# Will this change to a Trainium2 kernel pass its check?

The kernel runs 3 model parts in a row (nemotron, olmoe, olmo) on the 8 cores of one Trainium2 chip. It is written with Tile and Bass and kept as a source tree under src/, which a build step joins into one file. The check builds it, runs it in the instruction-level simulator with the race detector on, and compares the outputs with a reference. The source before the change passes.

## The change

~~~diff
--- a/src/common/stream.py
+++ b/src/common/stream.py
@@ -7,12 +7,9 @@
     source: Any
     part: Any = None
     piece: int | None = None
-    def start(self, queue, rows=slice(None)):
+    def start(self, queue):
         kw = {} if self.piece is None else {"max_dma_last_dim": self.piece}
-        out = self.tile[:] if self.part is None else self.part
-        return queue.dma_start(out=out[rows], in_=self.source[rows], **kw)
-    def cuts(self):
-        return (slice(0, 108), slice(108, 128)) if self.source.shape[0] == 128 else (slice(None),)
+        return queue.dma_start(out=self.tile[:] if self.part is None else self.part, in_=self.source, **kw)
 def cut(area, name, source, sizes, piece=None):
     loads, slices, at = [], [], 0
     for n in sizes:
@@ -29,7 +26,7 @@
         self.tc, self.nc = tc, tc.nc
         self.lanes = [tc.alloc_semaphore(f"lane{k}") for k in range(self.LANES)]
         self.loads, self.last = 0, {}
-    def load(self, name, loads, after=(), spare=True):
+    def load(self, name, loads, after=()):
         done, count = {}, {}
         with self.tc.tile_critical(name=f"load_{name}", done=done) as section:
             for load in loads:
@@ -37,10 +34,8 @@
                 self.loads += 1
                 if before := count.get(lane, 0):
                     self.nc.sync.wait_ge(lane, before)
-                cuts = load.cuts() if spare else (slice(None),)
-                count[lane] = before + 16 * len(cuts)
-                for rows in cuts:
-                    load.start(self.nc.sync, rows).then_inc(lane, 16)
+                count[lane] = before + 16
+                load.start(self.nc.sync).then_inc(lane, 16)
                 done[lane, count[lane]] = [load.tile]
                 self.last[lane] = load.tile
         for one in after:
--- a/src/nemotron/loads.py
+++ b/src/nemotron/loads.py
@@ -32,7 +32,7 @@
 def out_proj(L):
     wo = L.ins["w_o"].rearrange("(r h p) f -> h p r f", r=N_CORES, h=HEADS)
     loads, L.w["w_o"] = zip(*(cut(L.sb.w_o, f"wo{h}", wo[h], [N_CORES]) for h in range(HEADS)))
-    return sum(loads, [])
+    return loads
 def norm2_gains(L):
     names = ("g_m", "b_m")
     L.gb2_rows = [L.sb.work.tile([KT, 128], BF16, f"{name}_rows") for name in names]
@@ -49,11 +49,13 @@
     return loads
 def load_first(L):
     L.w = {"w_up": {}}
-    L.stream.load("n_first", k_q_v(L) + norm2_gains(L) + out_proj(L), spare=False)
+    first = k_q_v(L) + norm2_gains(L)
+    *out, L.last_out = out_proj(L)
+    L.stream.load("n_first", first + sum(out, []))
 def load_between(L, behind):
-    L.stream.load("n_between", sum([up_proj(L, 0, r, r + 2) for r in (0, 2)], []), behind, spare=False)
+    L.stream.load("n_between", L.last_out + up_proj(L, 0, 0, 2), behind)
 def load_second(L, behind):
-    cuts = [(0, r, r + 2) for r in (4, 6)] + [(n, r, r + 2) for n in (1, 2) for r in range(0, N_CORES, 2)]
+    cuts = [(0, r, r + 2) for r in (2, 4, 6)] + [(n, r, r + 2) for n in (1, 2) for r in range(0, N_CORES, 2)]
     loads = sum([up_proj(L, *one) for one in cuts] + [down_proj(L, g) for g in range(2)], [])
     L.stream.load("n_second", loads, behind)
 
--- a/src/olmo/finish.py
+++ b/src/olmo/finish.py
@@ -2,8 +2,8 @@
 from src.common.norms import inverse_sqrt
 from src.common.pe import keep_warm
 from src.common.routes import COLLECT_ENGINES
-from src.olmo.config import B, D, NL, ROW, ROWS2
-TRANSFERS = 4
+from src.olmo.config import B, D, NL, Q, ROW, ROWS2
+TRANSFERS = 3 + Q
 WARM_Z = 12
 def finish(L):
     L.d_mine = L.sb.mlp.tile([B, ROW], F32, "d_mine")
@@ -22,9 +22,10 @@
 def first_residual_rows(L):
     L.x1n = L.sb.rows.tile([128, 4, NL], BF16, "x1n")
     L.nc.gpsimd.memset(L.x1n[32:64], 0.0)
-    for n in range(2):
-        half = L.x1[:, 1024 * n : 1024 * (n + 1)].rearrange("b (r n) -> b r n", r=4)
-        L.nc.vector.tensor_copy(L.x1n[64 * n : 64 * n + B], half)
+    for q, x1 in enumerate(L.x1):
+        n, first = q // 2, 2 * (q % 2)
+        out = L.x1n[64 * n : 64 * n + B, first : first + 2]
+        L.nc.vector.tensor_copy(out, x1[:].rearrange("b (r n) -> b r n", r=2))
 def sum_partials(L):
     nc = L.nc
     tiles = [L.ps("sum", [128, 128]) for _ in range(2)]
--- a/src/olmo/mlp.py
+++ b/src/olmo/mlp.py
@@ -3,8 +3,9 @@
 from src.common.exchange import COLUMNS
 from src.common.order import relay
 from src.common.pe import copy_by, in_banks, transposed
-from src.olmo.config import B, D, DC, FH, HC
+from src.olmo.config import B, D, DC, FH, HC, Q
 from src.olmo.loads import units
+from src.olmo.project import transpose_x1
 def mlp(L):
     nc, tile = L.nc, L.sb.mlp.tile
     L.hid = [tile([B, HC], BF16, f"o_hid{k}") for k in range(2)]
@@ -13,7 +14,11 @@
     L.sg = L.sb.rows.tile([B, 2, HC], F32, "sg")
     silu_table(nc)
     L.ps_gu = [L.ps("gu", [128, HC]) for _ in range(2)]
-    gate_up(L, 0, range(DC))
+    for q in range(Q + 1):
+        if q < Q:
+            transpose_x1(L, q)
+        if q:
+            gate_up(L, 0, range(4 * q - 4, 4 * q))
     silu_product(L, 0)
     gate_up(L, 1, range(DC // 2))
     transpose_hidden(L, 0)
--- a/src/olmo/project.py
+++ b/src/olmo/project.py
@@ -1,5 +1,5 @@
 from src.common.base import ACT, ALU, BF16, F32
-from src.common.exchange import TOKEN_ROWS
+from src.common.exchange import STACK, TOKEN_ROWS
 from src.common.norms import inverse_sqrt, square_sum
 from src.common.pe import accumulate, copy_by, in_banks, keep_warm, transposed
 from src.olmo.config import B, D, DC, HL, MINE, Q
@@ -14,7 +14,6 @@
     keep_warm(L, WARM_PARTS)
     first_residual(L)
     keep_warm(L, WARM_X1)
-    transpose_x1(L)
 def partial_rows(L):
     nc = L.nc
     part = L.sb.mlp.tile([B, D], BF16, "o_part")
@@ -50,11 +49,12 @@
     inverse_sqrt(nc, r[:], total[:], L.eps, 1.0 / D)
     mine = tile([128, 512], BF16, "x1_mine")
     nc.vector.scalar_tensor_tensor(mine[:], scaled[:], r[:], L.ps_own[:], ALU.mult, ALU.add)
-    pairs = [(L.x1[:, 512 * q : 512 * (q + 1)], mine[32 * q : 32 * q + MINE]) for q in range(Q)]
-    L.xchg.gather_parts(pairs, L.x1)
-def transpose_x1(L):
-    L.x1t = L.sb.mlp.tile([128, DC, B], BF16, "x1t")
-    columns = [L.x1[:, 512 * k + i : 512 * (k + 1) : 4] for k in range(DC // 4) for i in range(4)]
-    transpose = transposed(L, columns, L.c.ident[:B, :B])
-    in_banks(L, "xt", L.x1t[:], DC // 2, lambda ps, c: L.xchg.received(transpose(ps, c), L.x1), BF16)
+    for q, x1 in enumerate(L.x1):
+        L.xchg.gather(x1[:], mine[32 * q : 32 * q + MINE], STACK)
+    L.x1t = tile([128, DC, B], BF16, "x1t")
+def transpose_x1(L, q):
+    transpose = transposed(L, [L.x1[q][:, i::4] for i in range(4)], L.c.ident[:B, :B])
+    fill = lambda ps, i: L.xchg.received(transpose(ps, i), L.x1[q])
+    move = lambda _, out, ps: copy_by(L.nc, q)(out=out, in_=ps)
+    in_banks(L, "xt", L.x1t[:, 4 * q : 4 * q + 4], 4, fill, BF16, move)
 
--- a/src/olmo/qkv.py
+++ b/src/olmo/qkv.py
@@ -2,19 +2,19 @@
 from src.common.constants import clear
 from src.common.norms import inverse_sqrt, share_sums, totals_along
 from src.common.pe import accumulate, in_banks
-from src.olmo.config import B, D, DC, GP, HD, HL, NG, NL, NR, NT, ROW, ROWS2, SG
+from src.olmo.config import B, D, DC, GP, HD, HL, NG, NL, NR, NT, Q, ROW, ROWS2, SG
 def make_sums_room(L):
     L.ss_all = L.sb.sums.tile([N_CORES, 2 * B], F32, "ss_all")
     return (L.ss_all,)
 def make_room(L):
     tile, late = L.sb.shared.tile, L.sb.shared_late.tile
     L.parts = tile([B, D], BF16, "o_parts")
-    L.x1 = tile([B, D], BF16, "x1")
+    L.x1 = [tile([B, D // Q], BF16, f"x1_{q}") for q in range(Q)]
     L.z_all = late([B, N_CORES, NL], BF16, "z_all")
     L.d_all = late([ROWS2, 4, ROW], F32, "d_all")
     clear(L.nc, L.d_all)
     L.v_dram = L.nc.dram_tensor("v_new_rows", [B, NL], BF16)
-    return L.parts, L.x1, L.z_all, L.d_all
+    return L.parts, *L.x1, L.z_all, L.d_all
 def take_x(L):
     nc, x = L.nc, L.x_halves
     L.xt = L.sb.work.tile([128, DC, B], BF16, "xt")
~~~

## Review

The change alters stream lane counts, moves the out_proj load of the last head to n_between, splits x1 into Q gathers and interleaves the transposes with gate_up. What do the present Stream.load and its semaphores look like?

~~~text
$ cat -n src/common/stream.py | sed -n '1,70p'
1	from typing import Any, NamedTuple
2	from src.common.base import BF16, KIB
3	from src.common.order import hold, let_go
4	BESIDE = 2 * KIB
5	class Load(NamedTuple):
6	    tile: Any
7	    source: Any
8	    part: Any = None
9	    piece: int | None = None
10	    def start(self, queue, rows=slice(None)):
11	        kw = {} if self.piece is None else {"max_dma_last_dim": self.piece}
12	        out = self.tile[:] if self.part is None else self.part
13	        return queue.dma_start(out=out[rows], in_=self.source[rows], **kw)
14	    def cuts(self):
15	        return (slice(0, 108), slice(108, 128)) if self.source.shape[0] == 128 else (slice(None),)
16	def cut(area, name, source, sizes, piece=None):
17	    loads, slices, at = [], [], 0
18	    for n in sizes:
19	        tile = area.tile([source.shape[0], n, *source.shape[2:]], BF16, f"{name}_{at}")
20	        loads.append(Load(tile, source[:, at : at + n], piece=piece))
21	        slices += [tile[:, i] for i in range(n)]
22	        at += n
23	    return loads, slices
24	def rows_of(weight, k):
25	    return weight.rearrange("(p k) n -> p k n", k=k)
26	class Stream:
27	    LANES = 8
28	    def __init__(self, tc):
29	        self.tc, self.nc = tc, tc.nc
30	        self.lanes = [tc.alloc_semaphore(f"lane{k}") for k in range(self.LANES)]
31	        self.loads, self.last = 0, {}
32	    def load(self, name, loads, after=(), spare=True):
33	        done, count = {}, {}
34	        with self.tc.tile_critical(name=f"load_{name}", done=done) as section:
35	            for load in loads:
36	                lane = self.lanes[self.loads % self.LANES]
37	                self.loads += 1
38	                if before := count.get(lane, 0):
39	                    self.nc.sync.wait_ge(lane, before)
40	                cuts = load.cuts() if spare else (slice(None),)
41	                count[lane] = before + 16 * len(cuts)
42	                for rows in cuts:
43	                    load.start(self.nc.sync, rows).then_inc(lane, 16)
44	                done[lane, count[lane]] = [load.tile]
45	                self.last[lane] = load.tile
46	        for one in after:
47	            hold(self.tc, section, one, "DMA engines reserved for an exchange")
48	    def single(self, load, beside=()):
49	        inst = load.start(self.nc.sync)
50	        for one in beside:
51	            let_go(self.tc, inst, one, "they write other partitions")
52	    def small(self, name, loads):
53	        sem = self.tc.alloc_semaphore(f"small_{name}")
54	        tiles = list({id(load.tile): load.tile for load in loads}.values())
55	        with self.tc.tile_critical(name=f"small_{name}", done={(sem, 16 * len(loads)): tiles}):
56	            for load in loads:
57	                load.start(self.nc.scalar).then_inc(sem, 16)
58	    def landed(self):
59	        return list(self.last.values())
~~~

In stream.py lane counts restart in each section and each load adds 16 or 32; the change makes it 16 for each load. How does exchange.py count transfers, allocate semaphores and order receives in a block?

~~~text
$ cat -n src/common/exchange.py | sed -n '1,80p'
1	from contextlib import contextmanager
2	from src.common.base import GROUPS, N_CORES
3	from src.common.collect import PointToPoint
4	from src.common.order import let_go
5	SLOTS = "R p f -> S p R f"
6	STACK = "R a f -> S (R a) f"
7	SLICES = "R p S f -> S p R f"
8	COLUMNS = "R p (S f) -> S p R f"
9	TOKEN_ROWS = "R (S a) f -> S (R a) f"
10	def whole(tile):
11	    return tile[(slice(None),) * len(tile.shape)]
12	class Exchange(PointToPoint):
13	    def __init__(self, tc):
14	        self.tc, self.nc = tc, tc.nc
15	        self.cc, self.slots = None, []
16	        self.sends = {}
17	        self.landed = []
18	        self.own, self.sources = None, []
19	        self.unsettled = {}
20	    @contextmanager
21	    def block(self, name, outs, transfers, own_sends=False):
22	        with self.tc.collective(
23	            replica_groups=GROUPS, sems=transfers + own_sends, shared_outs=[whole(t) for t in outs], stream=name
24	        ) as self.cc:
25	            self.slots, self.landed = list(self.cc.sems), list(outs)
26	            self.own, self.sources = self.slots.pop() if own_sends else None, []
27	            if own_sends:
28	                self.unsettled[name] = self.cc, self.own, self.sources
29	            yield self
30	        assert not self.slots, f"{name}: {len(self.slots)} semaphores too many"
31	        self.cc = None
32	    def settle(self, name):
33	        cc, own, sources = self.unsettled.pop(name)
34	        total = sum(count for _, count in sources)
35	        cc.wait_inc(own, total, acquire_for_writing=[src for src, _ in sources], block_collective=True)
36	    def slot(self):
37	        return self.slots.pop(0)
38	    def _broadcast(self, pairs, whole, own=True, **pattern):
39	        sem, total, how = self.slot(), 0, {"local_sem": self.own} if own and self.own else {}
40	        for dst, src in pairs:
41	            total += self.cc.remote_dma_broadcast_einops(dst, src, remote_sem=sem, **pattern, **how)
42	            if how:
43	                self.sources.append((src, self.nc.gpsimd.remote_dma_broadcast_local_sem_inc))
44	            self.sends.setdefault(dst.tensor.name, []).append(self.cc.last_trigger)
45	        return self.cc.wait_inc(sem, total, acquire=[whole])
46	    def gather(self, dst, src, pattern=SLOTS):
47	        return self._broadcast([(dst, src)], dst, repeat=pattern)
48	    def gather_parts(self, pairs, whole, pattern=STACK):
49	        return self._broadcast(pairs, whole[:], repeat=pattern)
50	    def scatter(self, dst, src, pattern=SLICES, sizes=None, own=True):
51	        return self._broadcast([(dst, src)], dst, own, rearrange=pattern, sizes=sizes)
52	    def hand_on(self, x, rows, src):
53	        columns = x[rows].rearrange("t (g r f) -> t g r f", g=src.shape[1], r=N_CORES)
54	        return self.gather(columns, src, "R p g f -> S p g R f")
55	    def received(self, inst, tile):
56	        for send in self.sent(tile):
57	            let_go(self.tc, inst, send, "the receive semaphore covers the send to oneself")
58	        return inst
59	    def reader(self, tile):
60	        return lambda inst: self.received(inst, tile)
61	    def sent(self, tile):
62	        return self.sends[tile[:].tensor.name]
~~~

exchange.py gives one semaphore per _broadcast and asserts every slot is used at block exit; received drops the order on a send for its own tile. What does project.py do around first_residual, its gather and the transposes?

~~~text
$ cat -n src/olmo/project.py | sed -n '1,60p'
1	from src.common.base import ACT, ALU, BF16, F32
2	from src.common.exchange import TOKEN_ROWS
3	from src.common.norms import inverse_sqrt, square_sum
4	from src.common.pe import accumulate, copy_by, in_banks, keep_warm, transposed
5	from src.olmo.config import B, D, DC, HL, MINE, Q
6	from src.olmo.loads import load_down
7	from src.olmo.prepare import build_gains
8	WARM_PARTS, WARM_X1 = 12, 46
9	def project(L):
10	    load_down(L)
11	    partial_rows(L)
12	    build_gains(L)
13	    own_residual(L)
14	    keep_warm(L, WARM_PARTS)
15	    first_residual(L)
16	    keep_warm(L, WARM_X1)
17	    transpose_x1(L)
18	def partial_rows(L):
19	    nc = L.nc
20	    part = L.sb.mlp.tile([B, D], BF16, "o_part")
21	    banks = [L.ps("y") for _ in range(2)]
22	    for j, ps in enumerate(banks):
23	        for h in range(HL):
24	            for n in range(2):
25	                nc.tensor.matmul(
26	                    ps[64 * n : 64 * n + B, :], L.mt[:, h, :], L.w["w_o"][j][h][n], start=h == 0, stop=h == HL - 1
27	                )
28	        for n in range(2):
29	            at = 1024 * j + 512 * n
30	            copy_by(nc, n)(out=part[:, at : at + 512], in_=ps[64 * n : 64 * n + B, :])
31	    L.xchg.scatter(L.parts[:], part[:], TOKEN_ROWS)
32	def quarters(L, name, selector, rows):
33	    ps = L.ps(name)
34	    out = lambda q: ps[32 * q : 32 * (q + 1), :]
35	    for q in range(Q):
36	        yield L.nc.tensor.matmul(out(q), selector[:], rows[:, 512 * q : 512 * (q + 1)], start=True, stop=True), ps
37	def own_residual(L):
38	    for _, L.ps_own in quarters(L, "own", L.own_rows, L.xn):
39	        pass
40	def first_residual(L):
41	    nc, tile = L.nc, L.sb.mlp.tile
42	    for inst, ps in quarters(L, "ysum", L.sum_rows, L.parts):
43	        L.xchg.received(inst, L.parts)
44	    junk, ss, r = tile([128, 512], BF16, "o_junk"), tile([128, 1], F32, "ss_a"), tile([128, 1], F32, "r_a")
45	    square_sum(nc, ss[:], ps[:], junk[:])
46	    scaled = tile([128, 512], F32, "y_scaled")
47	    nc.vector.tensor_tensor(scaled[:], ps[:], L.gain_a[:], ALU.mult)
48	    total = L.ps("t", [128, 1])
49	    accumulate(nc, total[:], [(L.fold[:], ss[:])])
50	    inverse_sqrt(nc, r[:], total[:], L.eps, 1.0 / D)
51	    mine = tile([128, 512], BF16, "x1_mine")
52	    nc.vector.scalar_tensor_tensor(mine[:], scaled[:], r[:], L.ps_own[:], ALU.mult, ALU.add)
53	    pairs = [(L.x1[:, 512 * q : 512 * (q + 1)], mine[32 * q : 32 * q + MINE]) for q in range(Q)]
54	    L.xchg.gather_parts(pairs, L.x1)
55	def transpose_x1(L):
56	    L.x1t = L.sb.mlp.tile([128, DC, B], BF16, "x1t")
57	    columns = [L.x1[:, 512 * k + i : 512 * (k + 1) : 4] for k in range(DC // 4) for i in range(4)]
58	    transpose = transposed(L, columns, L.c.ident[:B, :B])
59	    in_banks(L, "xt", L.x1t[:], DC // 2, lambda ps, c: L.xchg.received(transpose(ps, c), L.x1), BF16)
~~~

In mlp.py, which PSUM tiles and what order of gate_up, silu_product and transposes meet the new interleaving of transpose_x1?

~~~text
$ cat -n src/olmo/mlp.py | sed -n '1,75p'
1	from src.common.activations import gated, norm_table, silu, silu_table
2	from src.common.base import BF16, F32
3	from src.common.exchange import COLUMNS
4	from src.common.order import relay
5	from src.common.pe import copy_by, in_banks, transposed
6	from src.olmo.config import B, D, DC, FH, HC
7	from src.olmo.loads import units
8	def mlp(L):
9	    nc, tile = L.nc, L.sb.mlp.tile
10	    L.hid = [tile([B, HC], BF16, f"o_hid{k}") for k in range(2)]
11	    L.hidt = [tile([128, FH, B], BF16, f"hidt{k}") for k in range(2)]
12	    L.z_mine = tile([B, D], BF16, "z_mine")
13	    L.sg = L.sb.rows.tile([B, 2, HC], F32, "sg")
14	    silu_table(nc)
15	    L.ps_gu = [L.ps("gu", [128, HC]) for _ in range(2)]
16	    gate_up(L, 0, range(DC))
17	    silu_product(L, 0)
18	    gate_up(L, 1, range(DC // 2))
19	    transpose_hidden(L, 0)
20	    gate_up(L, 1, range(DC // 2, DC))
21	    silu_product(L, 1)
22	    norm_table(nc)
23	    L.ps_z = [[L.ps("z", [128, 512]) for _ in range(2)] for _ in range(2)]
24	    down(L, range(3))
25	    transpose_hidden(L, 1)
26	    down(L, range(3, FH))
27	    finish_down(L)
28	    L.xchg.scatter(L.z_all[:], L.z_mine[:], COLUMNS)
29	def gate_up(L, half, chunks):
30	    cols = slice(HC * half, HC * (half + 1))
31	    for c in chunks:
32	        for row, name in ((0, "w_gate"), (64, "w_up")):
33	            ps = L.ps_gu[half][row : row + B, :]
34	            L.nc.tensor.matmul(ps, L.x1t[:, c, :], L.w[name][c][:, cols], start=c == 0, stop=c == DC - 1)
35	def silu_product(L, half):
36	    ps, sg = L.ps_gu[half], L.sg[:, half, :]
37	    silu(L.nc, sg, ps[:B, :])
38	    gated(L.nc, L.hid[half][:], ps[64 : 64 + B, :], sg)
39	def transpose_hidden(L, half):
40	    blocks = [L.hid[half][:, units(half, f)] for f in range(FH)]
41	    move = lambda _, out, ps: copy_by(L.nc, 1 - half)(out=out, in_=ps)
42	    in_banks(L, "hidt", L.hidt[half][:], FH, transposed(L, blocks, L.c.ident[:B, :B]), BF16, move)
43	def down_block(L, half, f, q):
44	    for n in range(2):
45	        last = L.nc.tensor.matmul(
46	            L.ps_z[n][q][64 * n : 64 * n + B, :], L.hidt[half][:, f, :], L.w["w_down"][half][f][q][n],
47	            start=half == f == 0, stop=half == 1 and f == FH - 1,
48	        )
49	    return last
50	def down(L, blocks):
51	    for f in blocks:
52	        for q in range(2):
53	            down_block(L, 0, f, q)
54	def finish_down(L):
55	    read, moved = (L.hidt[1], *L.down_tiles[1]), (L.z_mine, *L.ps_z[0], *L.ps_z[1])
56	    with relay(L, "o_finish_down", read, moved, one_count=True) as by_hand:
57	        for f in range(FH):
58	            for q in range(2):
59	                last = down_block(L, 1, f, q)
60	                if f == FH - 1:
61	                    by_hand.made(last)
62	        for n in range(2):
63	            for q in range(2):
64	                at, ps = 1024 * q + 512 * n, L.ps_z[n][q][64 * n : 64 * n + B, :]
65	                by_hand.move(n, q + 1, lambda: copy_by(L.nc, n)(out=L.z_mine[:, at : at + 512], in_=ps))
~~~

In finish.py, where is first_residual_rows called and which transfers does the OLMo finish make with the exchange?

~~~text
$ cat -n src/olmo/finish.py | sed -n '1,75p'
1	from src.common.base import ACT, ALU, AXIS, BF16, F32, N_CORES
2	from src.common.norms import inverse_sqrt
3	from src.common.pe import keep_warm
4	from src.common.routes import COLLECT_ENGINES
5	from src.olmo.config import B, D, NL, ROW, ROWS2
6	TRANSFERS = 4
7	WARM_Z = 12
8	def finish(L):
9	    L.d_mine = L.sb.mlp.tile([B, ROW], F32, "d_mine")
10	    L.junk = [L.sb.mlp.tile([B, 128], BF16, f"o_junk{n}") for n in range(2)]
11	    L.ss_m = L.sb.mlp.tile([ROWS2, 1], F32, "ss_m")
12	    L.nc.gpsimd.memset(L.ss_m[:], 1.0)
13	    first_residual_rows(L)
14	    L.xchg.settle("olmo")
15	    keep_warm(L, WARM_Z)
16	    sum_partials(L)
17	    place = lambda r: L.d_all[64 * (r // 4) : 64 * (r // 4) + B, r % 4, :]
18	    L.xchg.collect([(place, L.d_mine[:])], (L.d_all,), engines=COLLECT_ENGINES)
19	    second_residual(L)
20	def bf16_rows(rows):
21	    return rows[:].bitcast(BF16)[:, :, :NL]
22	def first_residual_rows(L):
23	    L.x1n = L.sb.rows.tile([128, 4, NL], BF16, "x1n")
24	    L.nc.gpsimd.memset(L.x1n[32:64], 0.0)
25	    for n in range(2):
26	        half = L.x1[:, 1024 * n : 1024 * (n + 1)].rearrange("b (r n) -> b r n", r=4)
27	        L.nc.vector.tensor_copy(L.x1n[64 * n : 64 * n + B], half)
28	def sum_partials(L):
29	    nc = L.nc
30	    tiles = [L.ps("sum", [128, 128]) for _ in range(2)]
31	    ps = [t[64 * n : 64 * n + B, :] for n, t in enumerate(tiles)]
32	    added, squared, scaled, packed = L.signals.take(4)
33	    out, gain, junk = L.d_mine[:].bitcast(BF16), L.gain_m[:], L.junk
34	    done = {
35	        (added, 1): [L.z_all, L.c.ident], (squared, 1): [], (scaled, 1): [],
36	        (packed, 2): [L.d_mine, L.gain_m, *junk, *tiles],
37	    }
38	    with L.signals.section("o_sum_partials", done):
39	        for r in range(N_CORES):
40	            for n in range(2):
41	                z = L.z_all[:, r, 128 * n : 128 * (n + 1)]
42	                last = nc.tensor.matmul(ps[n], L.c.ident[:B, :B], z, start=r == 0, stop=r == N_CORES - 1)
43	        last.then_inc(added, 1)
44	        nc.scalar.wait_ge(added, 1)
45	        nc.vector.wait_ge(added, 1)
46	        for n in range(2):
47	            if n:
48	                nc.scalar.wait_ge(scaled, 1)
49	                nc.vector.wait_ge(squared, 1)
50	            at = NL // 2 + n
51	            nc.scalar.activation(junk[n][:], ps[n], ACT.Square, accum_out=L.d_mine[:, at : at + 1]).then_inc(
52	                packed if n else squared, 1
53	            )
54	            cols = slice(128 * (1 - n), 128 * (2 - n))
55	            scale = nc.vector.tensor_tensor(out[:, cols], ps[1 - n], gain[:, cols], ALU.mult)
56	            scale.then_inc(packed if n else scaled, 1)
57	def second_residual(L):
58	    nc = L.nc
59	    half = [L.d_all[64 * n : 64 * n + B, :, NL // 2 :] for n in range(2)]
60	    parts = L.sb.mlp.tile([B, 2], F32, "ss_parts")
61	    for n in range(2):
62	        nc.vector.tensor_reduce(parts[:, n : n + 1], half[n], AXIS.XY, ALU.add)
63	    for n in range(2):
64	        nc.vector.tensor_tensor(L.ss_m[64 * n : 64 * n + B], parts[:, 0:1], parts[:, 1:2], ALU.add)
65	    inverse_sqrt(nc, L.ss_m[:], L.ss_m[:], L.eps, 1.0 / D)
66	    res = L.sb.rows.tile([128, 4, NL], BF16, "res")
67	    nc.vector.scalar_tensor_tensor(res[:ROWS2], bf16_rows(L.d_all), L.ss_m[:], L.x1n[:ROWS2], ALU.mult, ALU.add)
68	    for n, queue in enumerate((nc.sync, nc.scalar)):
69	        rows = res[64 * n : 64 * n + B].rearrange("b r n -> b (r n)")
70	        queue.dma_start(out=L.out[:, 1024 * n : 1024 * (n + 1)], in_=rows)
~~~

In common/pe.py, how do in_banks, transposed and copy_by call the fill and move functions that transpose_x1 now passes?

~~~text
$ cat -n src/common/pe.py | sed -n '1,75p'
1	from src.common.base import ACT, ALU, F32, bcast_mid
2	def accumulate(nc, out, pairs, start=True, stop=True, each=None, **how):
3	    pairs = list(pairs)
4	    for i, (lhsT, rhs) in enumerate(pairs):
5	        last = nc.tensor.matmul(
6	            out, lhsT=lhsT, rhs=rhs, start=start and i == 0, stop=stop and i == len(pairs) - 1, **how
7	        )
8	        if each:
9	            each(last)
10	    return last
11	def side_by_side(nc, out, width, pairs, start=True, stop=True):
12	    for i, (lhsT, rhs) in enumerate(pairs):
13	        nc.tensor.matmul(
14	            out[:, i * width : (i + 1) * width], lhsT=lhsT, rhs=rhs, start=start and i == 0, stop=stop,
15	            skip_group_check=True,
16	        )
17	def copy_by(nc, k):
18	    return nc.scalar.copy if k % 2 else nc.vector.tensor_copy
19	def in_banks(L, name, out, size, fill, dtype=F32, move=None):
20	    n = out.shape[1]
21	    for k, at in enumerate(range(0, n, size)):
22	        part = out[:, at : min(at + size, n)]
23	        ps = L.ps(name, list(part.shape), dtype)
24	        for i in range(part.shape[1]):
25	            fill(ps[:, i], at + i)
26	        if move:
27	            last = move(k, part, ps[:])
28	        else:
29	            last = copy_by(L.nc, k)(out=part, in_=ps[:])
30	        first = last if at == 0 else first
31	    return first
32	def transposed(L, blocks, ident=None):
33	    ident = L.c.ident[:] if ident is None else ident
34	    return lambda ps, i: L.nc.tensor.transpose(ps, blocks[i], ident)
35	def move_scaled(nc, k, out, ps, gain):
36	    if k % 2 == 0:
37	        return nc.vector.tensor_tensor(out=out, in0=ps, in1=bcast_mid(gain, out.shape[2]), op=ALU.mult)
38	    for j in range(out.shape[1]):
39	        last = nc.scalar.activation(out=out[:, j], in_=ps[:, j], func=ACT.Copy, scale=gain[:, j : j + 1])
40	    return last
41	def times_gain(L, gain, size):
42	    return lambda k, out, ps: move_scaled(L.nc, 0, out, ps, gain[:, size * k : size * (k + 1)])
43	def by_dve(L):
44	    return lambda _, out, ps: L.nc.vector.tensor_copy(out, ps)
45	def row_to_all(nc, ps, row, ones):
46	    nc.tensor.matmul(ps, lhsT=ones, rhs=row, start=True, stop=True)
47	def spread_rows(nc, ps, rows, spread):
48	    accumulate(nc, ps, ((spread[:, j], rows[:, j]) for j in range(8)))
49	def keep_warm(L, n, bank="warm", behind=None, each=lambda inst: inst):
50	    if not n:
51	        return
52	    nc, zeros, cols = L.nc, L.c.zeros, L.warm_cols
53	    ps = L.ps(bank)
54	    if behind is not None:
55	        k = behind.shape[0]
56	        each(nc.tensor.matmul(ps[:, :8], lhsT=zeros[:k, :128], rhs=behind, start=True, stop=True))
57	    for _ in range(n):
58	        last = nc.tensor.matmul(ps[:, 0:cols], lhsT=zeros[:, 0:128], rhs=zeros[:, 0:cols], start=True, stop=True)
59	    return last
~~~

Open hazards: the gu and xt banks held together, four receive counts and slots, lane counts of 16, w_o of the last head behind n_between's hold, and x1 in four tiles. What does nemotron/loads.py allocate and order?

~~~text
$ cat -n src/nemotron/loads.py | sed -n '1,75p'
1	from src.common.base import BF16, F32, N_CORES
2	from src.common.stream import Load, cut
3	from src.nemotron.config import D, FF_T, HEADS, KT, NEXT_D, ROT, T, TH, TQ, XB, XC
4	def by_partition(w):
5	    return w.rearrange("(b p c) f -> p b c f", b=XB, p=128)
6	def load_inputs(L, make_identities, ones_under):
7	    nc, ins, work = L.nc, L.ins, L.sb.work
8	    L.g1 = work.tile([128, KT], BF16, "g1")
9	    g_a = ins["g_a"][:].rearrange("(b p c) -> p b c", b=XB, p=128)
10	    L.stream.single(Load(L.g1, g_a, L.g1[:].rearrange("p (b c) -> p b c", b=XB)))
11	    L.x = [L.sb.x.tile([TH + 1, 2, D // XB], BF16, f"x{b}") for b in range(XB)]
12	    L.b_row = work.tile([128, D // XB], BF16, "b_row")
13	    nc.vector.memset(L.b_row[:].bitcast(F32), 0.0)
14	    make_identities(L)
15	    ones = [ones_under(L, 0, nc.vector), ones_under(L, 1, nc.gpsimd)]
16	    x = ins["x"].rearrange("(a p) (b f) -> b p a f", p=TH, b=XB)
17	    for b in range(XB):
18	        L.stream.single(Load(L.x[b], x[b], L.x[b][0:TH]), ones)
19	    L.trig = work.tile([2 * TQ, T // TQ, ROT], BF16, "trig")
20	    loads = [Load(L.b_row, ins["b_a"][:].rearrange("(b f) -> b f", b=XB), L.b_row[0:XB])]
21	    for i, name in enumerate(("cos", "sin")):
22	        loads.append(Load(L.trig, ins[name].rearrange("(q s) f -> q s f", q=TQ), L.trig[i * TQ : (i + 1) * TQ]))
23	    L.stream.small("n_vectors", loads)
24	def k_q_v(L):
25	    loads = []
26	    for name, n in (("w_k", XC), ("w_q", 4), ("w_v", XC)):
27	        for b in range(XB):
28	            some, slices = cut(L.sb.w_qkv, f"{name}{b}", by_partition(L.ins[name])[:, b], [n] * (XC // n))
29	            loads += some
30	            L.w.setdefault(name, []).extend(slices)
31	    return loads
32	def out_proj(L):
33	    wo = L.ins["w_o"].rearrange("(r h p) f -> h p r f", r=N_CORES, h=HEADS)
34	    loads, L.w["w_o"] = zip(*(cut(L.sb.w_o, f"wo{h}", wo[h], [N_CORES]) for h in range(HEADS)))
35	    return sum(loads, [])
36	def norm2_gains(L):
37	    names = ("g_m", "b_m")
38	    L.gb2_rows = [L.sb.work.tile([KT, 128], BF16, f"{name}_rows") for name in names]
39	    return [Load(t, L.ins[name][:].rearrange("(k p) -> k p", p=128)) for t, name in zip(L.gb2_rows, names)]
40	def up_proj(L, n, lo, hi):
41	    wu = L.ins["w_up"].rearrange("(r n p) f -> n p r f", r=N_CORES, n=3)
42	    loads, slices = cut(L.sb.w_up, f"wu{n}_{lo}", wu[n][:, lo:hi], [hi - lo])
43	    L.w["w_up"] |= {(n, r): one for r, one in zip(range(lo, hi), slices)}
44	    return loads
45	def down_proj(L, g):
46	    wd = L.ins["w_down"].rearrange("(i p) f -> p i f", p=128)
47	    columns, tiles = (slice(NEXT_D, D), [3, 3, 3]) if g else (slice(0, NEXT_D), [3, 3, 2, 1])
48	    loads, L.w["w_down", g] = cut(L.sb.w_down, f"wd{g}", wd[:, :, columns], tiles)
49	    return loads
50	def load_first(L):
51	    L.w = {"w_up": {}}
52	    L.stream.load("n_first", k_q_v(L) + norm2_gains(L) + out_proj(L), spare=False)
53	def load_between(L, behind):
54	    L.stream.load("n_between", sum([up_proj(L, 0, r, r + 2) for r in (0, 2)], []), behind, spare=False)
55	def load_second(L, behind):
56	    cuts = [(0, r, r + 2) for r in (4, 6)] + [(n, r, r + 2) for n in (1, 2) for r in range(0, N_CORES, 2)]
57	    loads = sum([up_proj(L, *one) for one in cuts] + [down_proj(L, g) for g in range(2)], [])
58	    L.stream.load("n_second", loads, behind)
~~~

Where are the bank maps, and where do load_between, load_first, landed and the last-head w_o have their callers and readers?

~~~text
$ grep -rnE '_BANKS|load_between|load_first|landed\(|w_o\"|\.lanes|def ps\(|def hold|def let_go|stream\.load\(|sb\.w_up|sb\.w_o|wo_area' src
src/nemotron/config.py:22:    return {"w_q": cols, "w_k": cols, "w_v": cols, "w_o": cols, "w_up": cols, "w_down": (EVERY, None)}
src/nemotron/start.py:7:from src.nemotron.loads import load_first, load_inputs
src/nemotron/start.py:18:    load_first(L)
src/nemotron/project.py:6:from src.nemotron.loads import load_between
src/nemotron/project.py:26:    load_between(L, [keep_warm(L, 26)])
src/nemotron/project.py:28:        pairs = ((w[:, n * 128 : (n + 1) * 128], L.mix_all[h](r)) for r, w in enumerate(L.w["w_o"][h]))
src/nemotron/plan.py:6:    "w_o": Span(R3, 18 * KIB, "n.start", "n.project"),
src/nemotron/loads.py:33:    wo = L.ins["w_o"].rearrange("(r h p) f -> h p r f", r=N_CORES, h=HEADS)
src/nemotron/loads.py:34:    loads, L.w["w_o"] = zip(*(cut(L.sb.w_o, f"wo{h}", wo[h], [N_CORES]) for h in range(HEADS)))
src/nemotron/loads.py:42:    loads, slices = cut(L.sb.w_up, f"wu{n}_{lo}", wu[n][:, lo:hi], [hi - lo])
src/nemotron/loads.py:50:def load_first(L):
src/nemotron/loads.py:52:    L.stream.load("n_first", k_q_v(L) + norm2_gains(L) + out_proj(L), spare=False)
src/nemotron/loads.py:53:def load_between(L, behind):
src/nemotron/loads.py:54:    L.stream.load("n_between", sum([up_proj(L, 0, r, r + 2) for r in (0, 2)], []), behind, spare=False)
src/nemotron/loads.py:58:    L.stream.load("n_second", loads, behind)
src/schedule.py:9:from src.nemotron.plan import BANKS as N_BANKS
src/schedule.py:19:from src.olmo.plan import BANKS as O_BANKS
src/schedule.py:31:from src.olmoe.plan import BANKS as E_BANKS
src/schedule.py:35:    n = Layer(p, "nemotron", p.outs[0], N_BANKS, warm_cols=128)
src/schedule.py:36:    e = Layer(p, "olmoe", p.outs[1], E_BANKS)
src/schedule.py:37:    o = Layer(p, "olmo", p.outs[2], O_BANKS)
src/schedule.py:60:        e_loads.load_first(e)
src/common/layer.py:16:        landed = [*self.stream.landed(), *self.xchg.landed, *read]
src/common/arena.py:25:    def holds(self, stage):
src/common/stream.py:30:        self.lanes = [tc.alloc_semaphore(f"lane{k}") for k in range(self.LANES)]
src/common/stream.py:36:                lane = self.lanes[self.loads % self.LANES]
src/common/stream.py:58:    def landed(self):
src/common/order.py:3:def hold(tc, inst, one, reason):
src/common/order.py:6:def let_go(tc, inst, one, reason):
src/olmoe/config.py:24:        "w_o": (EVERY, None),
src/olmoe/rows.py:14:    L.stream.load("e_gate_1", half_loads(L, 1, "w_gate"))
src/olmoe/rows.py:32:        accumulate(L.nc, ps, ((L.mixT[:, h], L.w["w_o"][h][:, cols]) for h in range(HL)))
src/olmoe/plan.py:5:    "w_o": Span(SIDE + 24 * KIB, 8 * KIB, "n.down", "e.rows"),
src/olmoe/loads.py:11:    loads, L.w["w_o"] = cut(L.sb.w_o, "wo", L.ins["w_o"].rearrange("(h p) c -> p h c", h=HL), [HL])
src/olmoe/loads.py:32:def load_first(L):
src/olmoe/loads.py:34:    L.stream.load("e_first", qkv_loads(L))
src/olmoe/loads.py:36:    L.stream.load("e_ahead", out_loads(L) + half_loads(L, 0, "w_gate"), behind)
src/olmoe/loads.py:40:    L.stream.load("e_up_1", loads)
src/olmoe/loads.py:42:    L.stream.load("e_down", down_loads(L, L.sb.w_down, range(AHEAD, XT)))
src/olmoe/loads.py:44:    L.stream.load("e_rest", half_loads(L, 0, "w_up"))
(52 lines in all)
~~~

load_between is called at nemotron/project.py 26 behind keep_warm, and w_o[h] is read at line 28; w_o lies in plan.py's R3 until n.project. In what order does project.py place the hold's keep_warm and the w_o matmuls?

~~~text
$ cat -n src/nemotron/project.py | sed -n '1,55p'
1	from src.common.base import ALU, BF16, N_CORES
2	from src.common.pe import accumulate, copy_by, keep_warm, side_by_side
3	from src.common.token_rows import TR
4	from src.nemotron.config import D, HEADS, NO, T, TH
5	from src.nemotron.gathered import Gathered
6	from src.nemotron.loads import load_between
7	from src.nemotron.norm2 import gains2
8	def project(L):
9	    L.own.read()
10	    gains2(L)
11	    project_out(L)
12	    first, last = (Gathered(L.sb.x2_all, f"x2_all{k}", n) for k, n in enumerate((2, 1)))
13	    L.x2_all = [first.part(0), first.part(1), last.part(0)]
14	    L.part = L.sb.keep.tile([2 * N_CORES, 2, T], BF16, "part")
15	    L.x2_rows = L.sb.x2_rows.tile([TR + (T - 128) // N_CORES, D], BF16, "x2_rows")
16	    with L.xchg.block("x2", (first.tile, last.tile, L.part, L.x2_rows), 5):
17	        x2c, done = send_x2(L, first, last)
18	        send_x2_rows(L, x2c)
19	    return done
20	def project_out(L):
21	    nc = L.nc
22	    L.x2_ps = [L.ps("x2") for _ in range(NO)]
23	    for n, ps in enumerate(L.x2_ps):
24	        own = (L.x_own[:, a, n * 128 : (n + 1) * 128] for a in range(2))
25	        side_by_side(nc, ps, TH, ((one, L.c.ident[:, 0:TH]) for one in own), stop=False)
26	    load_between(L, [keep_warm(L, 26)])
27	    for h, n in ((0, 0), (0, 1), (0, 2), (1, 0), (2, 0), (1, 1), (2, 1), (1, 2), (2, 2)):
28	        pairs = ((w[:, n * 128 : (n + 1) * 128], L.mix_all[h](r)) for r, w in enumerate(L.w["w_o"][h]))
29	        each = L.xchg.reader(L.mix_all[h].tile)
30	        accumulate(nc, L.x2_ps[n][:, 0:T], pairs, start=False, stop=h == HEADS - 1, each=each, skip_group_check=True)
31	def send_x2(L, first, last):
32	    nc, work = L.nc, L.sb.work
33	    tiles = [work.tile([128, n, T], BF16, f"x2c{k}") for k, n in enumerate((2, 1))]
34	    x2c = [tiles[0][:, 0], tiles[0][:, 1], tiles[1][:, 0]]
35	    sq = work.tile([128, NO, T], BF16, "x2sq")
36	    sums = L.ps("sums")
37	    for n, ps in enumerate(L.x2_ps):
38	        done = nc.vector.tensor_tensor(out=x2c[n], in0=ps[:, 0:T], in1=L.c_bc[:], op=ALU.add)
39	        if n:
40	            (first, last)[n - 1].gather(L, tiles[n - 1])
41	    for n in range(NO):
42	        nc.vector.tensor_tensor(out=sq[:, n, :], in0=x2c[n], in1=x2c[n], op=ALU.mult)
43	        for i, src in enumerate((x2c[n], sq[:, n, :])):
44	            nc.tensor.matmul(
45	                sums[:, 0:T], lhsT=L.unit_cols[:, i, :], rhs=src, start=n + i == 0, stop=n == NO - 1,
46	                skip_group_check=True,
47	            )
48	    hilo = work.tile([2, 2, T], BF16, "hilo")
49	    nc.scalar.copy(out=hilo[:, 0, :], in_=sums[0:2, 0:T])
50	    nc.vector.tensor_tensor(out=hilo[:, 1, :], in0=sums[0:2, 0:T], in1=hilo[:, 0, :], op=ALU.subtract)
51	    L.xchg.gather(L.part[:], hilo[:], "R p a f -> S (R p) a f")
52	    return x2c, done
53	def send_x2_rows(L, x2c):
54	    for k, (tokens, rows) in enumerate(((slice(0, 128), slice(0, TR)), (slice(128, T), slice(TR, None)))):
55	        n = tokens.stop - tokens.start
~~~

For the gu and xt bank hazard, what banks does olmo/plan.py give to gu, xt, warm, own, ysum, hidt and z, and where does it place mlp, shared and rows?

~~~text
$ cat -n src/olmo/plan.py | sed -n '1,70p'
1	from src.common.arena import LOW, MID, R2, R3, R4, R5, R6, SIDE, Span
2	from src.common.base import KIB
3	AREAS = {
4	    "w_qkv": Span(MID, 24 * KIB, "e.down", "o.attend"),
5	    "keys": Span(MID + 24 * KIB, 40 * KIB, "e.down", "o.attend"),
6	    "last_keys": Span(SIDE, 8 * KIB, "e.finish", "o.attend"),
7	    "values": Span(LOW, 48 * KIB, "e.finish", "o.values"),
8	    "w_o": Span(MID, 8 * KIB, "o.values", "o.project"),
9	    "gate_up": Span(MID + 8 * KIB, 64 * KIB, "o.values", "o.mlp"),
10	    "w_down": Span(LOW, 32 * KIB, "o.project", "o.mlp"),
11	    "sums": Span(SIDE + 30 * KIB, 512, "e.gather", "o.attend"),
12	    "shared": Span(R3, 9216, "o.start", "o.finish"),
13	    "shared_late": Span(R2, 6176, "o.start", "o.finish"),
14	    "x_halves": Span(SIDE + 22 * KIB, 8 * KIB, "e.gather", "o.start"),
15	    "x": Span(R2 + 6176, 4096, "o.start", "o.mlp"),
16	    "work": Span(R5, 5632, "o.start", "o.values"),
17	    "weights": Span(LOW + 48 * KIB, 16 * KIB, "o.values", "o.project"),
18	    "mlp": Span(SIDE + 8 * KIB, 24 * KIB, "o.project", "o.finish"),
19	    "rows": Span(LOW + 32 * KIB, 10 * KIB, "o.mlp", "o.finish"),
20	    "const": Span(R4, 9216, "e.expand", "o.finish"),
21	    "small": Span(R6, 5984, "e.expand", "o.finish"),
22	}
23	SHORT = ("xt", "v", "t", "kt", "et", "hidt", "warm")
24	LONG = ("qk", "ss", "col", "rot", "s", "mix", "den", "gain", "y", "own", "ysum", "gu", "z", "sum")
25	BANKS = {
26	    "short": (0, 1, 2), **dict.fromkeys(SHORT, "short"),
27	    "long": (3, 4, 5, 6, 7), **dict.fromkeys(LONG, "long"),
28	}
~~~

In common/arena.py, how is a bank name turned into a tile, and how do stages and spans release the memory that w_o and w_up tiles take?

~~~text
$ cat -n src/common/arena.py | sed -n '1,70p'
1	from collections import Counter
2	from contextlib import contextmanager
3	from itertools import combinations
4	from types import SimpleNamespace
5	from typing import NamedTuple
6	from src.common.base import BF16, F32, KIB, bytes_of
7	from src.common.stages import STAGES
8	SBUF_BYTES = 212832
9	BANK_BYTES = 2 * KIB
10	LOW = 0
11	MID = 64 * KIB
12	SIDE = 128 * KIB
13	R0 = 160 * KIB
14	R1 = R0 + 2560
15	R2 = R1 + 4096
16	R3 = R2 + 12288
17	R4 = R3 + 9216
18	R5 = R4 + 9216
19	R6 = R5 + 5632
20	class Span(NamedTuple):
21	    at: int
22	    size: int
23	    first: str
24	    last: str
25	    def holds(self, stage):
26	        return STAGES.index(self.first) <= STAGES.index(stage) <= STAGES.index(self.last)
27	    def meets(self, other):
28	        bytes_meet = self.at < other.at + other.size and other.at < self.at + self.size
29	        return bytes_meet and (self.holds(other.first) or other.holds(self.first))
30	class Area:
31	    def __init__(self, arena, name, span):
32	        self.arena, self.name, self.span, self.next = arena, name, span, 0
33	    def tile(self, shape, dtype, name, at=None):
34	        start = self.next if at is None else at
35	        end = start + bytes_of(shape, dtype)
36	        self.next = max(self.next, end)
37	        assert end <= self.span.size, f"{self.name}: {name} ends {end - self.span.size} bytes too late"
38	        assert self.span.holds(self.arena.now), f"{self.name} is not there in {self.arena.now}"
39	        return self.arena.sbuf.tile(shape, dtype, name=name, offset=self.span.at + start)
40	    def slots(self, n, shape, dtype, name):
41	        for turn in range(1 << 30):
42	            yield self.tile(shape, dtype, name, at=turn % n * bytes_of(shape, dtype))
43	class Banks:
44	    def __init__(self, arena, plan):
45	        self.arena, self.plan, self.turns = arena, plan, Counter()
46	        for name in plan:
47	            assert isinstance(plan[name], int) or self._ring(name), f"{name} has no banks"
48	    def _ring(self, name):
49	        while isinstance(self.plan[name], str):
50	            name = self.plan[name]
51	        return name
52	    def __call__(self, name, shape=None, dtype=F32):
53	        ring = self._ring(name)
54	        bank = self.plan[ring]
55	        if not isinstance(bank, int):
56	            bank = bank[self.turns[ring] % len(bank)]
57	            self.turns[ring] += 1
58	        shape = shape or [128, BANK_BYTES // (2 if dtype == BF16 else 4)]
59	        return self.arena.psum.tile(shape, dtype, name=f"ps_{name}", offset=BANK_BYTES * bank)
60	class Arena:
61	    def __init__(self, sbuf, psum, plans):
62	        self.sbuf, self.psum, self.plans, self.now = sbuf, psum, plans, STAGES[0]
63	        spans = {f"{layer}.{name}": span for layer, plan in plans.items() for name, span in plan.items()}
64	        for name, span in spans.items():
65	            assert span.at % 32 == 0 and span.at + span.size <= SBUF_BYTES, f"{name} is outside SBUF"
66	        for (a, one), (b, other) in combinations(spans.items(), 2):
67	            assert not one.meets(other), f"{a} and {b} share bytes in one stage"
68	    def enter(self, stage):
69	        assert STAGES.index(stage) >= STAGES.index(self.now), f"{stage} comes before {self.now}"
70	        self.now = stage
~~~

Olmo plan puts xt in ring short (0,1,2) and gu in ring long (3 to 7), so they share no bank; w_o's last load sits behind keep_warm, ahead of its matmuls. For the slot count, how many slots does collect.py take, given that finish.py 18 calls collect with engines=COLLECT_ENGINES and one piece?

~~~text
$ cat -n src/common/collect.py | sed -n '1,70p'
1	import concourse.bass as bass
2	from src.common.base import N_CORES
3	from src.common.routes import PORTS, arms, engines_between, port_rows, route_to
4	def _dst(arm, rank, ap, sem):
5	    pid, rid, _ = route_to(arm, rank)
6	    return bass.Dst(ap, rid=rid, pnc=pid, write_sem=sem.sem)
7	def _rows_by_engine(reach, first):
8	    pairs = []
9	    for engine in range(PORTS):
10	        ports = (engine,) if reach == 0xFFFF else (engine, engine ^ 4)
11	        rows = [p for port in ports for p in port_rows(port) if p.start >= first]
12	        if reach >> engine & 1 and rows:
13	            pairs.append((engine, rows))
14	    return pairs
15	class PointToPoint:
16	    def collect(self, pieces, whole, engines=0xFFFF, in_place=False, local=False):
17	        sem, own = self.slot(), self.own if local else None
18	        masks = [engines_between(r, 0) & engines for r in range(N_CORES)]
19	        if in_place:
20	            masks[0] = 0
21	        if local:
22	            assert len({mask.bit_count() for mask in masks}) == 1
23	            self.sources += [(src, masks[0].bit_count()) for _, src in pieces]
24	        for arm, rank in arms(self.tc):
25	            pid, rid, _ = route_to(arm, 0)
26	            for place, src in pieces if masks[rank] else ():
27	                self.cc.remote_dma(
28	                    place(rank), src, remote_sem=sem, local_sem=own, pid=pid, routing_id=rid,
29	                    dma_engine_mask=masks[rank],
30	                )
31	            if rank == 0:
32	                total = len(pieces) * sum(m.bit_count() for m in masks)
33	                self.cc.wait_inc(sem, total, acquire=[tile[(slice(None),) * len(tile.shape)] for tile in whole])
34	    def collect_by_ports(self, place, src, groups, first=0):
35	        sems = [self.slot() for _ in groups]
36	        for arm, rank in arms(self.tc):
37	            for sem, ranks in zip(sems, groups):
38	                if rank and rank in ranks:
39	                    self._send_by_ports(arm, 0, place(rank), src, sem, first)
40	                elif not rank:
41	                    total = sum(len(_rows_by_engine(engines_between(r, 0), first)) for r in ranks)
42	                    self.cc.wait_inc(sem, total, acquire=[place(r)[:] for r in ranks])
43	    def _send_by_ports(self, arm, rank, out, in_, sem, first):
44	        transfers = []
45	        for engine, rows in _rows_by_engine(route_to(arm, rank)[2], first):
46	            pieces = [([in_[p]], [_dst(arm, rank, out[p], sem)]) for p in rows]
47	            transfers.append(bass.RemoteDMATransfer(dma_engine_mask=1 << engine, pieces=pieces))
48	        self.cc.remote_dma_fused(transfers)
49	    def to_team(self, out, src, size, spared=4):
50	        sem = self.slot()
51	        for arm, rank in arms(self.tc):
52	            me, pieces = rank % size, [[] for _ in range(PORTS)]
53	            for port in range(PORTS):
54	                for n in range(1, size):
55	                    m = (n + me) % size
56	                    for h, p in enumerate(port_rows(port)):
57	                        engine = port if port >= spared else port + 2 * spared + spared * h
58	                        pieces[engine].append(([src[p]], [_dst(arm, rank - me + m, out[p, me], sem)]))
59	            self.cc.remote_dma_fused(
60	                [bass.RemoteDMATransfer(dma_engine_mask=1 << e, pieces=pieces[e]) for e in range(spared, PORTS)]
61	            )
62	            self.cc.wait_inc(sem, (PORTS - spared) * (size - 1), acquire=[out[:]])
~~~

collect.py line 17 takes one slot, so seven slots are used. The hazards named earlier are closed below, apart from what step 6 leaves open. What does the check of the changed kernel return?

## Verdict

1. Each load in Stream.load becomes one DMA that adds 16. Before, a load cut into two row ranges added 32 and its done count covered both cuts; now the count covers one DMA.
2. The w_o tile of the last head moves to n_between. Its hold is on keep_warm (project.py 26), traced before the h=2 matmuls of lines 27 to 30, so no cycle is visible; the done value still guards those matmuls.
3. x1 becomes four 1024-byte tiles (512 BF16), after parts' 4096 bytes: 8192 of the 9216 bytes of shared. Each gather takes its own slot; _broadcast counts its own total. sends is keyed by the tile's tensor name, so received calls let_go for that tile's send and for no other x1 tile's send. Slots: parts 1, x1 4, z 1, collect 1, making 7, as TRANSFERS says.
4. The greatest risk is a cycle between transposes and gate_up. xt uses banks 0 to 2, gu banks 3 to 7. The PE work is traced in the order T0, T1, G0, T2, G1, T3, G2, G3; T3 reuses T0's bank after its copy. The copies depend on nothing later.
5. Quarter q fills chunks 4q to 4q+3 and, on the partitions from 64(q//2), the two positions of x1n's second axis from 2(q%2), the same values.
6. Still open: the scheduler's final SP order, likely harmless.

Forecast: passes.

## The check

~~~text
tile_stack_nemotron_olmoe_olmo_b.py: 51 modules, 2819 lines
Relative error of output 0 in the simulator: 6.171e-03
Relative error of output 1 in the simulator: 7.142e-03
Relative error of output 2 in the simulator: 8.822e-03
1 passed
~~~

## What the pass rests on

The run printed 1 passed with three relative errors, so the forecast of a pass held; the run does not test its reasons one by one. The safety is taken to rest most on each gather's receive wait naming its own tile. This trial names L.parts in the fourth gather's wait instead. Does the check then report an unordered access to x1_3?

In project.py the fourth gather's wait_inc names x1_3 in acquire, so the transposes of x1_3 wait for the arrivals that it counts. The received call drops their order on this core's own send, and no line read shows another wait in its place. With L.parts named instead, the first three receive waits name other x1 tiles, and no printed line makes T3 wait for the fourth count. The race detector should report the fourth send's write against the transpose or the later vector copy in finish.py.

~~~diff
--- a/src/olmo/project.py
+++ b/src/olmo/project.py
@@ -50,7 +50,7 @@
     mine = tile([128, 512], BF16, "x1_mine")
     nc.vector.scalar_tensor_tensor(mine[:], scaled[:], r[:], L.ps_own[:], ALU.mult, ALU.add)
     for q, x1 in enumerate(L.x1):
-        L.xchg.gather(x1[:], mine[32 * q : 32 * q + MINE], STACK)
+        L.xchg._broadcast([(x1[:], mine[32 * q : 32 * q + MINE])], L.parts[:] if q == Q - 1 else x1[:], repeat=STACK)
     L.x1t = tile([128, DC, B], BF16, "x1t")
 def transpose_x1(L, q):
     transpose = transposed(L, [L.x1[q][:, i::4] for i in range(4)], L.c.ident[:B, :B])
~~~

The build should succeed and the run should fail with a RaceCondition on x1_3 between a remote write and its transpose. If the transpose runs before the arrival, the read check likely speaks first.

~~~text
tile_stack_nemotron_olmoe_olmo_b.py: 51 modules, 2819 lines
E   concourse.bass_interp.WorkerRaceCondition: Worker process crashed during simulation: 2 (exit code 1), 3 (exit code 1), 4 (exit code 1), 5 (exit code 1), 6 (exit code 1), 7 (exit code 1)
E   Worker 2 raised bass_rust.RaceCondition: Multi-core race on x1_3_4486: prior op issued by core 1, current op issued by core 1 (detected on core 1)
E   READ(x1_3_4486) without proper synchronization with prior op WRITE(x1_3_4486) that updates collective_8_88 to 22, but this READ only waited on collective_8_88 >= 20.
E   Prior Instruction I-5270 :  PL RemoteDMABroadcastHostgenTriggerAnt out=[dt.bfloat16@x1_3_4486_set:[[512, 48], [1, 512]]] in=[dt.bfloat16@x1_mine_5262_set+49152:[[512, 6], [1, 512]]] contiguous_bytes=1024 remote_sem=123 remote_sem_name=collective_8_88 local_sem_update=SyncUpdate(sync_type='semaphore', id=116, ant_name='collective_2_88', update_mode='sem-add-imm', update_value=16, update_reg=None) src_stride_d=0 src_stride_i=262144 src_stride_j=0 dst_stride_s=1572864 dst_stride_i=262144 dst_stride_j=0 dim_i=6 dim_j=1 dst_shared=False cce=0 cce_dtype=0 replica_group_size=8 port_peer_only=False  layer=timed_kernel
E   Current Instruction I-8703 :  PE Ldweights in=[dt.bfloat16@x1_3_4486_set:[[512, 48], [4, 128]]] is_transpose=True tile_size=(64, 128) tile_position=(0, 0)  layer=timed_kernel
E   Prior WRITE AP: PhysicalAccessPattern(ap=[[512, 6], [1, 512]], offset=3072, dtype=dt.bfloat16, dynamic_ap_info=None, memref='x1_3_4486', memsetref='x1_3_4486_set', shape_register=None, bass_ap=None)
E   Current READ AP: PhysicalAccessPattern(ap=[[512, 48], [4, 128]], offset=0, dtype=dt.bfloat16, dynamic_ap_info=None, memref='x1_3_4486', memsetref='x1_3_4486_set', shape_register=None, bass_ap=None)
E   Shadow view of prior WRITE:3187
E   Shadow view of current READ:3254
E   Prior Instruction Traceback:
E     File "test_sim_stack_nemotron_olmoe_olmo_b.py", line 1161, in test_tile_stack_nemotron_olmoe_olmo_b
E       _rtest()
E     File "test_sim_stack_nemotron_olmoe_olmo_b.py", line 867, in test_tile_stack_nemotron_olmoe_olmo_b
E       _ret = tile_stack_nemotron_olmoe_olmo_b_kernel(tc, ins, outs)
E     File "src/main.py:17, in tile_stack_nemotron_olmoe_olmo_b_kernel
E       schedule__run(common_layer__Program(tc, arena, ins, outs))
E     File "src/schedule.py:40, in schedule__run
E       schedule__olmo(p.arena.enter, n, e, o, p)
E     File "src/schedule.py:129, in schedule__olmo
E       olmo_project__project(o)
E     File "src/olmo/project.py:15, in olmo_project__project
E       olmo_project__first_residual(L)
E     File "src/olmo/project.py:53, in olmo_project__first_residual
E       L.xchg._broadcast([(x1[:], mine[32 * q : 32 * q + olmo_config__MINE])], L.parts[:] if q == olmo_config__Q - 1 else x1[:], repeat=common_exchange__STACK)
E     File "src/common/exchange.py:41, in _broadcast
E       total += self.cc.remote_dma_broadcast_einops(dst, src, remote_sem=sem, **pattern, **how)
E     File "concourse/tile.py", line 989, in remote_dma_broadcast_einops
E     File "concourse/bass.py", line 830, in remote_dma_broadcast_einops
E   Current Instruction Traceback:
E     File "test_sim_stack_nemotron_olmoe_olmo_b.py", line 1161, in test_tile_stack_nemotron_olmoe_olmo_b
E       _rtest()
E     File "test_sim_stack_nemotron_olmoe_olmo_b.py", line 867, in test_tile_stack_nemotron_olmoe_olmo_b
E       _ret = tile_stack_nemotron_olmoe_olmo_b_kernel(tc, ins, outs)
E     File "src/main.py:17, in tile_stack_nemotron_olmoe_olmo_b_kernel
E       schedule__run(common_layer__Program(tc, arena, ins, outs))
E     File "src/schedule.py:40, in schedule__run
E       schedule__olmo(p.arena.enter, n, e, o, p)
E     File "src/schedule.py:131, in schedule__olmo
...
E     File "src/common/pe.py:34, in <lambda>
E       return lambda ps, i: L.nc.tensor.transpose(ps, blocks[i], ident)
E   caused by RuntimeError: in instruction I-8703: OpDebugInfo(OpDebugInfoData { op_name: None, tensorizer_id: None, filename: Some("tile_stack_nemotron_olmoe_olmo_b.py"), lineno: Some(708), bass_funcname: Some("common_pe__transposed.<locals>.<lambda>"), kernel_name: Some("test_tile_stack_nemotron_olmoe_olmo_b:timed_kernel"), 
E   (The other workers' errors are in this exception's `raised`, and on stderr.)
1 failed
~~~

## Why

In src/olmo/project.py each of the four gathers sends into its own x1 tile, and exchange.py's _broadcast gives it its own semaphore and a wait_inc whose acquire names that tile. The received call drops each transpose's order on the core's own send to that tile. With L.parts named in the fourth wait instead, the run raised RaceCondition: PE's transposed read of x1_3 had waited for collective_8_88 only at 20, while core 1's own broadcast write raised it to 22. With the tile named, the check passed. These runs do not isolate the PSUM banks, the stream lane counts or the moved w_o load.

In these runs the transposes of x1 held where the receive wait for every send named the tile they read, and failed where the fourth send's wait named L.parts instead.

Read before the verdict: src/common/stream.py:1-70, src/common/exchange.py:1-80, src/olmo/project.py:1-60, src/olmo/mlp.py:1-75, src/olmo/finish.py:1-75, src/common/pe.py:1-75, src/nemotron/loads.py:1-75, src/nemotron/project.py:1-55, src/olmo/plan.py:1-70, src/common/arena.py:1-70, src/common/collect.py:1-70.
